# Will this change to a Trainium2 kernel pass its check?

The kernel runs 3 model parts in a row (pe, gru, lumina) on the 8 cores of one Trainium2 chip. It is written with Tile and Bass and kept as a source tree under src/, which a build step joins into one file. The check builds it, runs it in the instruction-level simulator with the race detector on, and compares the outputs with a reference. The source before the change passes.

## The change

~~~diff
--- a/src/pe/attention.py
+++ b/src/pe/attention.py
@@ -21,7 +21,7 @@
     if n == 0:
         s.ht.wait(nc.tensor, 10)
     if n == 1:
-        s.t1.wait(nc.tensor, max(count(turns, "dve", "kq", m) for m in (1, 2)))
+        s.t1.wait(nc.tensor, max(count(turns, "dve", "kq", m) for m in (2, 4)))
     q = slice(BLOCKS[b], BLOCKS[b] + Q)
     for kt in range(2):
         j = 2 * (n % PER) + kt
@@ -40,7 +40,7 @@
     if n % PER == 0:
         s.nd.wait(nc.tensor, 2 * b - 2)
     if n in (0, PER):
-        s.nk.wait(nc.tensor, count(turns, "dve", "XY", 4 if n == 0 else 1))
+        s.nk.wait(nc.tensor, count(turns, "dve", "XY", 6 if n == 0 else 3))
     s.vv.wait(nc.tensor, min(n + 1, 5))
     for kt in range(2):
         j = 2 * (n % PER) + kt
--- a/src/pe/config.py
+++ b/src/pe/config.py
@@ -6,5 +6,5 @@
 FIRST = 512
 G, E = 96, 64
 STEPS, SEQ = 6, 16
-GROUPS = {"K": ((0, 256), (256, 512), (768, 512)), "Q": ((0, 512), (512, 256), (768, 512))}
+GROUPS = {"K": ((0, 256), (256, 512), (768, 256), (1024, 256)), "Q": ((0, 256), (256, 512), (768, 512))}
 
--- a/src/pe/front.py
+++ b/src/pe/front.py
@@ -7,19 +7,20 @@
 def names(op, *numbers):
     return " ".join(f"{op}{n}" for n in numbers)
 LAST = attention.PER * len(attention.BLOCKS)
-PE = """H6 M H14 T0 H7 T1 H6 T2 B K0 T3 T4 x0 V0 Q0 T5 c0 c1 T6 c2 c3 K1 T7 T8 c4 c5 y0 T9 x1 k0 q0 V1 K2 k1 V2 x2 k2
-        s0 V3 s1 s2 w0 V4 s3 w1 Q1 s4 w2 s5 w3 y1 s6 w4 Q2a q1 s7 w5 Q2b s8 w6 s9 w7 y2 s10 w8 s11 w9 q2
-        """ + " ".join(f"s{n + 2} w{n}" for n in range(10, LAST - 2)) + f" w{LAST - 2} w{LAST - 1}"
-ACT = "T0 T1 W T2 B K0 T3 T4 V0 Q0 T5 c0 c1 T6 c2 c3 K1 T7 T8 c4 c5 T9 V1 K2 V2 e0 V3 e1 e2 V4 e3 Q1 e4 e5 e6 e7 Q2 " + names("e", *range(8, LAST))
-DVE = """S0 G0 N0 S1 G1 S2 N1 G2 A W N2 S3 G3 S4 N3 G4 S5 N4 G5 x0 S6 N5 G6 X0 S7 N6 G7 S8 N7 G8 S9 N8 G9 y0 N9
-         x1 Y0 X1 k0 q0 x2 X2 Z0 k1 k2 y1 Y1 Z1 q1 d0 y2 Y2 Z2 q2 d1 d2 d3 d4"""
-POOL = "R0 R1 R2 R3 R4 D0 R5 D1 R6 D2 R7 D3 R8 R9 D4 D5"
+PE = """H14 T0 H3 c0 c1 H3 T1 H3 c2 H3 T2 B K0 T3 Q0 c3 c4 c5 T4 x0 V0 T5 V1 T6 K1 T7 T8 y0 K2 T9 x1 k0 q0
+        x2 K3 V2a x3 V2b k1 k2 k3 s0 Q1a V3a s1 s2 w0 Q1b s3 w1 V3b y1 q1 s4 w2 V4 w3 s5 w4 s6 w5 Q2a s7 s8 w6 Q2b
+        s9 w7 s10 w8 y2 s11 w9 s12 w10 q2 s13 w11
+        """ + " ".join(f"s{n + 2} w{n}" for n in range(12, LAST - 2)) + f" w{LAST - 2} w{LAST - 1}"
+ACT = "T0 c0 c1 T1 c2 W T2 B K0 T3 Q0 c3 c4 c5 T4 V0 T5 V1 T6 K1 T7 T8 K2 T9 K3 V2 e0 e1 e2 Q1 e3 V3 e4 V4 e5 e6 e7 Q2 " + names("e", *range(8, LAST))
+DVE = """S0 G0 N0 S1 G1 S2 N1 G2 A W N2 S3 G3 S4 N3 G4 x0 S5 N4 G5 X0 S6 N5 G6 S7 N6 G7 S8 N7 G8 S9 N8 G9 y0 N9
+         x1 Y0 x2 X1 k0 x3 X2 q0 X3 Z0 k1 k2 k3 y1 q1 Y1 Z1 f0 d0 f1 y2 f2 Y2 Z2 q2 f3 d1 f4 f5 d2 f6 f7 d3 d4"""
+POOL = "R0 D0 D1 R1 D2 R2 D3 D4 R3 D5 R4 R5 R6 R7 R8 R9"
 TURNS = Turns(pe=PE, act=ACT, dve=DVE)
 UNIT = {"K": 0, "Q": 1, "k": 0, "q": 1, "x": 0, "y": 1, "X": 0, "Y": 1}
 def section(tc, a, t, k, ins, stream):
     nc, tk = tc.nc, {}
     s = Sems(tc, "pf", own="ws fg fin", pe="bm tr ct pj rt nr pv st2 po fl qt", act="be ht cs qb vv ex ln qs",
-             dve="vec st ag hr t1 qc ro sq nk kb bd cl fm rc nd", pool="ve rs wo cd bz")
+             dve="vec st ag hr t1 qc ro sq nk kb bd cl fm rc nd wo", pool="ve rs cd bz")
     def pe(order):
         for op, i, part in steps(order):
             m = 2 * i + UNIT.get(op, 0)
@@ -36,7 +37,7 @@
             elif op == "c":
                 qkv.table_block(nc, a, t, k, s, i)
             elif op == "V":
-                qkv.values(nc, a, t, s, TURNS, i)
+                qkv.values(nc, a, t, s, i, part)
             elif op in "KQ":
                 qkv.project(nc, a, t, s, TURNS, m, part)
             elif op in "sw":
@@ -80,6 +81,8 @@
                 qkv.bound(nc, t, s, TURNS, i)
             elif op == "d":
                 attention.divide(nc, a, t, k, s, i)
+            elif op == "f":
+                proj.fold_scale(nc, t, s, stream, tk, i)
             else:
                 qkv.combine(nc, a, t, s, TURNS, m)
     def pool(order):
@@ -94,22 +97,24 @@
     with tc.tile_critical(name="pe_front", done=done):
         tk.update(l_load.cond(nc, t, ins, stream))
         tk.update(load.first(nc, t, ins, stream))
+        load.tables(nc, t, ins, stream, tk, nc.gpsimd, 0)
+        pe("H6 M")
+        mod.silu(nc, a, t, s)
+        nc.scalar.preload_act_table_set("natural_log_exp_and_others")
+        load.tables(nc, t, ins, stream, tk, nc.scalar, 1)
         tk.update(load.second(nc, t, s, ins, stream, tk))
         tk.update(l_load.modulation(nc, t, ins, stream))
         tk.update(load.rows(nc, t, ins, stream))
         s.bz.up(nc.gpsimd.memset(t["bvrow"][:, :], 0.0))
         pool(POOL)
         pe(PE)
-        mod.silu(nc, a, t, s)
-        nc.scalar.preload_act_table_set("natural_log_exp_and_others")
         act(ACT)
         dve(DVE)
         attention.report(nc, a, t, s)
         s.vv.wait(nc.sync, 5)
-        s.ro.wait(nc.sync, 6)
+        s.ro.wait(nc.sync, 7)
         tk["w_mod"].append(l_load.w_mod(nc, t, ins, stream, 2))
         tk["w_down"] = load.down(nc, t, ins, stream, 1)
-        proj.fold_scale(nc, t, s, stream, tk, qkv.count(TURNS, "dve", "kq", 4))
         close(nc, a, s, done, "dve act pe pool", [(s.fg, ["flag", "send"])])
     return tk
 
--- a/src/pe/ln_a.py
+++ b/src/pe/ln_a.py
@@ -13,17 +13,17 @@
     b_a, one = t["gb_a"][:, 1, :], t["ones"][0:1, 0:1]
     for m in range(2):
         for ch in range(c.K):
-            pe.matmul(a.bank(5, 1, at=m), lhsT=t["wraw"][:, m, ch, :], rhs=b_a[:, ch : ch + 1], start=ch == 0, stop=False)
-        pe.matmul(a.bank(5, 1, at=m), lhsT=t["braw"][:, m, :], rhs=one, start=False, stop=True)
-    row = a.bank(5, 128, rows=slice(0, 1), at=64)
+            pe.matmul(a.bank(6, 1, at=m), lhsT=t["wraw"][:, m, ch, :], rhs=b_a[:, ch : ch + 1], start=ch == 0, stop=False)
+        pe.matmul(a.bank(6, 1, at=m), lhsT=t["braw"][:, m, :], rhs=one, start=False, stop=True)
+    row = a.bank(6, 128, rows=slice(0, 1), at=64)
     for ch in range(c.K):
         pe.matmul(row, lhsT=b_a[:, ch : ch + 1], rhs=t["wraw"][:, 2, ch, :], start=ch == 0, stop=False)
     s.bm.up(pe.matmul(row, lhsT=one, rhs=t["braw"][:, 2, :], start=False, stop=True))
 def store_biases(nc, a, t, s):
     s.bm.wait(nc.scalar, 1)
     s.bz.wait(nc.scalar, 1)
-    nc.scalar.copy(t["beff"][:, 0:2], a.bank(5, 2))
-    s.be.up(nc.scalar.copy(t["bvrow"][0:1, :], a.bank(5, 128, rows=slice(0, 1), at=64)))
+    nc.scalar.copy(t["beff"][:, 0:2], a.bank(6, 2))
+    s.be.up(nc.scalar.copy(t["bvrow"][0:1, :], a.bank(6, 128, rows=slice(0, 1), at=64)))
 def scale_weights(nc, t, s, stream, tk, eng, chunks):
     s.vec.wait(eng, 1)
     for ticket in tk["w"]:
--- a/src/pe/load.py
+++ b/src/pe/load.py
@@ -13,8 +13,6 @@
         if i in weights:
             m, name = weights[i]
             k["w"].append(stream.load(sp, t["wraw"][:, m, :, :], ins[name].rearrange("(p j) n -> p j n", j=8)))
-        if i in (4, 5):
-            k["cs"] += rope.load(stream, sp, ins[("pe_cos", "pe_sin")[i - 4]], t["csrow"], i - 4, ((0, 4), (512, 4), (1024, 2)))
     k["gb"] = [stream.load(act, t["gb_a"][:, j, :], ins[name].rearrange("(p j) -> p j", j=8)) for j, name in enumerate(("pe_g_a", "pe_b_a"))]
     k["b"] = [stream.load(act, t["braw"][:, j, :], ins[name][:].partition_broadcast(1)) for j, name in enumerate(("pe_b_q", "pe_b_k", "pe_b_v"))]
     return k
@@ -24,6 +22,8 @@
         nc.sync.dma_start(out=t["xo_g"][16 * s : 16 * s + 16, :], in_=g[s, bass.ds(pid * 16, 16), :])
     for n in range(2):
         nc.sync.dma_start(out=t["xo_e"][64 * n : 64 * n + 64, :], in_=ins["pe_x"][bass.ds(pid * 64, 64), 512 * n : 512 * n + 512])
+def tables(nc, t, ins, stream, tk, queue, j):
+    tk["cs"] += rope.load(stream, queue, ins[("pe_cos", "pe_sin")[j]], t["csrow"], j, ((0, 4), (512, 4), (1024, 2)))
 def second(nc, t, s, ins, stream, tk):
     k = {}
     for ticket in tk["w"] + tk["cs"] + tk["gb"] + tk["b"]:
--- a/src/pe/proj.py
+++ b/src/pe/proj.py
@@ -7,12 +7,10 @@
     return t["bc_" + own][0 : OWN[own], i + 1 if own == "g" else i, :]
 def place(a, own, n=0):
     return a.bank(n, rows=slice(0, 96)) if own == "g" else a.bank(2)
-def fold_scale(nc, t, s, stream, tk, ready):
-    s.ro.wait(nc.gpsimd, ready)
-    stream.need(nc.gpsimd, tk["ls_a"])
-    for ch in range(c.K):
-        stream.need(nc.gpsimd, tk["w_o"][ch // 4])
-        s.wo.up(nc.gpsimd.tensor_tensor(out=t["w_o"][:, ch, :], in0=t["w_o"][:, ch, :], in1=t["bc_g"][:, 0, :], op=ALU.mult))
+def fold_scale(nc, t, s, stream, tk, ch):
+    stream.need(nc.vector, tk["ls_a"])
+    stream.need(nc.vector, tk["w_o"][ch // 4])
+    s.wo.up(nc.vector.tensor_tensor(out=t["w_o"][:, ch, :], in0=t["w_o"][:, ch, :], in1=t["bc_g"][:, 0, :], op=ALU.mult))
 def prepare(nc, t, s, stream, tk):
     for ticket in (tk["b_o"], tk["ls_a"]):
         stream.need(nc.vector, ticket)
--- a/src/pe/qkv.py
+++ b/src/pe/qkv.py
@@ -5,8 +5,11 @@
 ALU = mybir.AluOpType
 AX = mybir.AxisListType
 OPS = ("KQ", "kq", "xy", "XY")
-BANK = (2, 3, 2, 6, 2, 7)
-TURN_BANK = (4, 5, 4, 6, 7, 7)
+BANK = (2, 3, 2, 3, 7, 6, 2)
+TURN_BANK = (4, 5, 4, 7, 5, 6, 7)
+BEFORE = {2: ("XY", 0), 3: ("XY", 1), 6: ("XY", 2)}
+TURN_BEFORE = {2: ("kq", 0), 4: ("kq", 1), 6: ("XY", 4), 3: ("kq", 6), 5: ("XY", 5)}
+V_BANK = 6
 def unit(m):
     name = "Q" if m % 2 else "K"
     return (0 if m % 2 else 1), *c.GROUPS[name][m // 2], name
@@ -26,7 +29,6 @@
     j, at, w, tile = block(x)
     s.cd.wait(nc.tensor, x + 1)
     s.cs.wait(nc.tensor, x - 1)
-    s.be.wait(nc.tensor, 1)
     for n in range(w):
         last = nc.tensor.transpose(a.bank_bf(4 + x % 2, 128, at=128 * n), t["csdup"][:, j, tile + n, :], k.ident)
     s.ct.up(last)
@@ -35,13 +37,16 @@
     s.ct.wait(nc.scalar, x + 1)
     out = t[("cosT", "sinT")[j]][:, at : at + 128 * w].rearrange("q (p n) -> q p n", n=w)
     s.cs.up(nc.scalar.copy(out, a.bank_bf(4 + x % 2, 128 * w).rearrange("q (n p) -> q p n", n=w)))
+def freed(nc, s, turns, by):
+    if by:
+        ops, m = by
+        (s.nk if ops == "XY" else s.t1).wait(nc.tensor, count(turns, "dve", ops, m))
 def project(nc, a, t, s, turns, m, part=""):
     col, at, n, _ = unit(m)
     s.ws.wait(nc.tensor, 8)
     s.ht.wait(nc.tensor, (at + n) // 128)
-    if m in (2, 4):
-        s.nk.wait(nc.tensor, count(turns, "dve", "XY", m - 2))
-    s.vv.wait(nc.tensor, {3: 5, 5: 4}.get(m, 0))
+    freed(nc, s, turns, BEFORE.get(m))
+    s.vv.wait(nc.tensor, 5 if m == 5 else 0)
     for ch in range(4 if part == "b" else 0, 4 if part == "a" else c.K):
         last = nc.tensor.matmul(a.bank(BANK[m], n), lhsT=t["wqkv"][:, col, ch, :], rhs=t["hT"][:, ch, at : at + n], start=ch == 0, stop=ch == c.K - 1, skip_group_check=True)
     if part != "a":
@@ -55,12 +60,7 @@
     col, at, n, _ = unit(m)
     s.qb.wait(nc.tensor, count(turns, "act", "KQ", m))
     s.cs.wait(nc.tensor, 6)
-    if m == 2:
-        s.t1.wait(nc.tensor, count(turns, "dve", "kq", 0))
-    elif m == 4:
-        s.vv.wait(nc.tensor, 2)
-    elif m in (3, 5):
-        s.nk.wait(nc.tensor, count(turns, "dve", "XY", m))
+    freed(nc, s, turns, TURN_BEFORE.get(m))
     s.rt.up(nc.tensor.matmul(a.bank(TURN_BANK[m], n), lhsT=k.rot, rhs=t["qk0"][:, col, at : at + n], start=True, stop=True, skip_group_check=True))
 def combine(nc, a, t, s, turns, m):
     col, at, n, name = unit(m)
@@ -74,7 +74,7 @@
     s.qc.wait(nc.vector, turn)
     s.ro.up(nc.vector.tensor_tensor(out=t[name][:, cols], in0=q, in1=tmp, op=ALU.add))
 MARGIN = 1 + 1 / 64
-K_ALL, Q_UNITS, OTHER, BIAS, LARGER = 3, 4, 8, 11, 14
+K_ALL, Q_UNITS, OTHER, BIAS, LARGER = 4, 5, 8, 11, 14
 def square(nc, t, s, turns, m):
     col, at, n, _ = unit(m)
     q = t["qk0"][:, col, at : at + n]
@@ -97,28 +97,27 @@
     first = K_ALL if u == 0 else Q_UNITS + u
     n = Q_UNITS + u + 1 - first
     if u == 0:
-        s.nk.wait(v, max(count(turns, "dve", "XY", m) for m in (0, 2, 4)))
-        step(v.tensor_reduce(out=x[:, K_ALL : K_ALL + 1], in_=x[:, 0:3], axis=AX.X, op=ALU.max))
+        s.nk.wait(v, max(count(turns, "dve", "XY", m) for m in (0, 2, 4, 6)))
+        step(v.tensor_reduce(out=x[:, K_ALL : K_ALL + 1], in_=x[:, 0:K_ALL], axis=AX.X, op=ALU.max))
     for h in range(2):
         last = v.tensor_copy(x[64 * h : 64 * h + 64, OTHER : OTHER + n], x[64 - 64 * h : 128 - 64 * h, first : first + n])
     step(last)
     step(v.tensor_tensor(out=x[:, LARGER + 2 - n : LARGER + 2], in0=x[:, first : first + n], in1=x[:, OTHER : OTHER + n], op=ALU.max))
     s.bd.up(v.tensor_scalar(x[:, BIAS + u : BIAS + u + 1], x[:, LARGER + 1 : LARGER + 2], x[:, LARGER : LARGER + 1], -c.SCALE * c.HEAD / 2 * MARGIN, ALU.add, ALU.mult))
-def values(nc, a, t, s, turns, v):
-    if v == 3:
-        s.t1.wait(nc.tensor, count(turns, "dve", "kq", 4))
+def values(nc, a, t, s, v, part=""):
     s.ws.wait(nc.tensor, 8)
     s.ht.wait(nc.tensor, 2 * v + 2)
     s.be.wait(nc.tensor, 1)
-    s.vv.wait(nc.tensor, v - 1)
-    for i in range(2):
-        ps = a.bank(6 + v % 2, 128, at=128 * i)
+    s.vv.wait(nc.tensor, v)
+    for i in {"": (0, 1), "a": (0,), "b": (1,)}[part]:
+        ps = a.bank(V_BANK, 128, at=128 * i)
         for ch in range(c.K):
             nc.tensor.matmul(ps, lhsT=t["hT"][:, ch, 128 * (2 * v + i) : 128 * (2 * v + i) + 128], rhs=t["wqkv"][:, 2, ch, :], start=ch == 0, stop=False)
         last = nc.tensor.matmul(ps, lhsT=t["ones"][:, :], rhs=t["bvrow"][:, :], start=False, stop=True)
-    s.pv.up(last)
+    if part != "a":
+        s.pv.up(last)
 def store_values(nc, a, t, s, v):
     s.pv.wait(nc.scalar, v + 1)
     out = t["V"][:, 2 * v : 2 * v + 2, :].rearrange("p n (x d) -> p n x d", x=3)[:, :, 0::2, :]
-    s.vv.up(nc.scalar.copy(out, a.bank(6 + v % 2, 256).rearrange("p (n x d) -> p n x d", n=2, x=2)))
+    s.vv.up(nc.scalar.copy(out, a.bank(V_BANK, 256).rearrange("p (n x d) -> p n x d", n=2, x=2)))
 
~~~

## Review

The diff rewrites the PE, ACT, DVE and POOL order strings and the setup calls in src/pe/front.py. Which operation does each letter start, and on which engine?

~~~text
$ cat -n src/pe/front.py | sed -n '1,80p'
1	from src.common.sems import Sems, close
2	from src.common.turns import Turns, steps
3	from src.common.warm import warm
4	from src.lumina import load as l_load
5	from src.lumina import mod
6	from src.pe import attention, attention_true_max, ln_a, load, proj, qkv
7	def names(op, *numbers):
8	    return " ".join(f"{op}{n}" for n in numbers)
9	LAST = attention.PER * len(attention.BLOCKS)
10	PE = """H6 M H14 T0 H7 T1 H6 T2 B K0 T3 T4 x0 V0 Q0 T5 c0 c1 T6 c2 c3 K1 T7 T8 c4 c5 y0 T9 x1 k0 q0 V1 K2 k1 V2 x2 k2
11	        s0 V3 s1 s2 w0 V4 s3 w1 Q1 s4 w2 s5 w3 y1 s6 w4 Q2a q1 s7 w5 Q2b s8 w6 s9 w7 y2 s10 w8 s11 w9 q2
12	        """ + " ".join(f"s{n + 2} w{n}" for n in range(10, LAST - 2)) + f" w{LAST - 2} w{LAST - 1}"
13	ACT = "T0 T1 W T2 B K0 T3 T4 V0 Q0 T5 c0 c1 T6 c2 c3 K1 T7 T8 c4 c5 T9 V1 K2 V2 e0 V3 e1 e2 V4 e3 Q1 e4 e5 e6 e7 Q2 " + names("e", *range(8, LAST))
14	DVE = """S0 G0 N0 S1 G1 S2 N1 G2 A W N2 S3 G3 S4 N3 G4 S5 N4 G5 x0 S6 N5 G6 X0 S7 N6 G7 S8 N7 G8 S9 N8 G9 y0 N9
15	         x1 Y0 X1 k0 q0 x2 X2 Z0 k1 k2 y1 Y1 Z1 q1 d0 y2 Y2 Z2 q2 d1 d2 d3 d4"""
16	POOL = "R0 R1 R2 R3 R4 D0 R5 D1 R6 D2 R7 D3 R8 R9 D4 D5"
17	TURNS = Turns(pe=PE, act=ACT, dve=DVE)
18	UNIT = {"K": 0, "Q": 1, "k": 0, "q": 1, "x": 0, "y": 1, "X": 0, "Y": 1}
19	def section(tc, a, t, k, ins, stream):
20	    nc, tk = tc.nc, {}
21	    s = Sems(tc, "pf", own="ws fg fin", pe="bm tr ct pj rt nr pv st2 po fl qt", act="be ht cs qb vv ex ln qs",
22	             dve="vec st ag hr t1 qc ro sq nk kb bd cl fm rc nd", pool="ve rs wo cd bz")
23	    def pe(order):
24	        for op, i, part in steps(order):
25	            m = 2 * i + UNIT.get(op, 0)
26	            if op == "M":
27	                mod.turn_cond(nc, a, t, k, s, stream, tk)
28	            elif op == "T":
29	                ln_a.transpose(nc, a, t, k, s, i)
30	            elif op == "B":
31	                ln_a.biases(nc, a, t, s, stream, tk)
32	            elif op == "H":
33	                warm(nc, a, t, i, 7)
34	            elif op in "xy":
35	                qkv.norms(nc, a, t, k, s, TURNS, m)
36	            elif op == "c":
37	                qkv.table_block(nc, a, t, k, s, i)
38	            elif op == "V":
39	                qkv.values(nc, a, t, s, TURNS, i)
40	            elif op in "KQ":
41	                qkv.project(nc, a, t, s, TURNS, m, part)
42	            elif op in "sw":
43	                (attention.scores if op == "s" else attention.weigh)(nc, a, t, s, TURNS, i)
44	            else:
45	                qkv.rotate(nc, a, t, k, s, TURNS, m)
46	    def act(order):
47	        for op, i, _ in steps(order):
48	            if op == "W":
49	                ln_a.scale_weights(nc, t, s, stream, tk, nc.scalar, range(4))
50	            elif op == "T":
51	                ln_a.evacuate(nc, a, t, s, i)
52	            elif op == "B":
53	                ln_a.store_biases(nc, a, t, s)
54	            elif op == "c":
55	                qkv.store_block(nc, a, t, s, i)
56	            elif op == "V":
57	                qkv.store_values(nc, a, t, s, i)
58	            elif op == "e":
59	                attention.exponentials(nc, a, t, s, i)
60	            else:
61	                qkv.add_bias(nc, a, t, s, TURNS, 2 * i + UNIT[op])
62	    def dve(order):
63	        for op, i, _ in steps(order):
64	            m = 2 * i + UNIT.get(op, 0)
65	            if op == "S":
66	                ln_a.stats(nc, t, s, stream, tk, i)
67	            elif op == "G":
68	                ln_a.aggregate(nc, t, s, i)
69	            elif op == "N":
70	                ln_a.normalize(nc, t, s, i)
71	            elif op == "A":
72	                ln_a.gain(nc, t, s, stream, tk)
73	            elif op == "W":
74	                ln_a.scale_weights(nc, t, s, stream, tk, nc.vector, range(4, 8))
75	            elif op in "xy":
76	                qkv.square(nc, t, s, TURNS, m)
77	            elif op in "XY":
78	                qkv.maximum(nc, a, t, s, TURNS, m)
79	            elif op == "Z":
80	                qkv.bound(nc, t, s, TURNS, i)
~~~

The read showed the letter map, for instance c to qkv.table_block and qkv.store_block, V to qkv.values, W to ln_a.scale_weights; the setup block starts after line 80 and was not printed. This read, from the diff's hunks in src/pe/qkv.py, asks which bank each PE write takes and which semaphore each copy waits for.

~~~text
$ cat -n src/pe/qkv.py | sed -n '1,80p'
1	from concourse import mybir
2	from src.common import rope
3	from src.pe import config as c
4	AF = mybir.ActivationFunctionType
5	ALU = mybir.AluOpType
6	AX = mybir.AxisListType
7	OPS = ("KQ", "kq", "xy", "XY")
8	BANK = (2, 3, 2, 6, 2, 7)
9	TURN_BANK = (4, 5, 4, 6, 7, 7)
10	def unit(m):
11	    name = "Q" if m % 2 else "K"
12	    return (0 if m % 2 else 1), *c.GROUPS[name][m // 2], name
13	def group(name, row):
14	    return 2 * max(g for g, (at, _) in enumerate(c.GROUPS[name]) if at <= row) + (name == "Q")
15	def count(turns, engine, ops, m):
16	    return turns(engine, ops, ops[m % 2], m // 2)
17	def duplicate(nc, t, s, stream, tk, x):
18	    stream.need(nc.gpsimd, tk["cs"][x])
19	    j, _, w, tile = block(x)
20	    for h in range(2):
21	        last = rope.duplicate(nc, t["csrow"], t["csdup"], slice(tile, tile + w), j, h)
22	    s.cd.up(last)
23	def block(x):
24	    return x // 3, *((0, 4, 0), (512, 4, 4), (1024, 2, 8))[x % 3]
25	def table_block(nc, a, t, k, s, x):
26	    j, at, w, tile = block(x)
27	    s.cd.wait(nc.tensor, x + 1)
28	    s.cs.wait(nc.tensor, x - 1)
29	    s.be.wait(nc.tensor, 1)
30	    for n in range(w):
31	        last = nc.tensor.transpose(a.bank_bf(4 + x % 2, 128, at=128 * n), t["csdup"][:, j, tile + n, :], k.ident)
32	    s.ct.up(last)
33	def store_block(nc, a, t, s, x):
34	    j, at, w, _ = block(x)
35	    s.ct.wait(nc.scalar, x + 1)
36	    out = t[("cosT", "sinT")[j]][:, at : at + 128 * w].rearrange("q (p n) -> q p n", n=w)
37	    s.cs.up(nc.scalar.copy(out, a.bank_bf(4 + x % 2, 128 * w).rearrange("q (n p) -> q p n", n=w)))
38	def project(nc, a, t, s, turns, m, part=""):
39	    col, at, n, _ = unit(m)
40	    s.ws.wait(nc.tensor, 8)
41	    s.ht.wait(nc.tensor, (at + n) // 128)
42	    if m in (2, 4):
43	        s.nk.wait(nc.tensor, count(turns, "dve", "XY", m - 2))
44	    s.vv.wait(nc.tensor, {3: 5, 5: 4}.get(m, 0))
45	    for ch in range(4 if part == "b" else 0, 4 if part == "a" else c.K):
46	        last = nc.tensor.matmul(a.bank(BANK[m], n), lhsT=t["wqkv"][:, col, ch, :], rhs=t["hT"][:, ch, at : at + n], start=ch == 0, stop=ch == c.K - 1, skip_group_check=True)
47	    if part != "a":
48	        s.pj.up(last)
49	def add_bias(nc, a, t, s, turns, m):
50	    col, at, n, _ = unit(m)
51	    s.be.wait(nc.scalar, 1)
52	    s.pj.wait(nc.scalar, count(turns, "pe", "KQ", m))
53	    s.qb.up(nc.scalar.activation(t["qk0"][:, col, at : at + n], a.bank(BANK[m], n), AF.Identity, bias=t["beff"][:, col : col + 1]))
54	def rotate(nc, a, t, k, s, turns, m):
55	    col, at, n, _ = unit(m)
56	    s.qb.wait(nc.tensor, count(turns, "act", "KQ", m))
57	    s.cs.wait(nc.tensor, 6)
58	    if m == 2:
59	        s.t1.wait(nc.tensor, count(turns, "dve", "kq", 0))
60	    elif m == 4:
61	        s.vv.wait(nc.tensor, 2)
62	    elif m in (3, 5):
63	        s.nk.wait(nc.tensor, count(turns, "dve", "XY", m))
64	    s.rt.up(nc.tensor.matmul(a.bank(TURN_BANK[m], n), lhsT=k.rot, rhs=t["qk0"][:, col, at : at + n], start=True, stop=True, skip_group_check=True))
65	def combine(nc, a, t, s, turns, m):
66	    col, at, n, name = unit(m)
67	    cols, turn = slice(at, at + n), count(turns, "dve", "kq", m)
68	    q, tmp = t["qk0"][:, col, cols], t["rope_tmp"][:, turn % 2, 0:n]
69	    s.cs.wait(nc.vector, 6)
70	    s.ro.wait(nc.vector, turn - 2)
71	    s.rt.wait(nc.vector, count(turns, "pe", "kq", m))
72	    s.t1.up(nc.vector.tensor_tensor(out=tmp, in0=a.bank(TURN_BANK[m], n), in1=t["sinT"][:, cols], op=ALU.mult))
73	    s.qc.up(nc.vector.tensor_tensor(out=q, in0=q, in1=t["cosT"][:, cols], op=ALU.mult))
74	    s.qc.wait(nc.vector, turn)
75	    s.ro.up(nc.vector.tensor_tensor(out=t[name][:, cols], in0=q, in1=tmp, op=ALU.add))
76	MARGIN = 1 + 1 / 64
77	K_ALL, Q_UNITS, OTHER, BIAS, LARGER = 3, 4, 8, 11, 14
78	def square(nc, t, s, turns, m):
79	    col, at, n, _ = unit(m)
80	    q = t["qk0"][:, col, at : at + n]
~~~

Lines 25 to 37 showed that table_block writes banks 4 and 5 and loses its wait for be, the only wait there on bias copies; norms was not printed. The hazards are a bank 4/5 reader before c0, the bank 6/7 owners, the nk and t1 counts, and a queue deadlock at f0. Which functions across src/ place data in PSUM, at which bank?

~~~text
$ grep -rnE '(bank|bank_bf|bank_f)\(|def (turn_cond|silu|warm)' src
src/pe/proj.py:9:    return a.bank(n, rows=slice(0, 96)) if own == "g" else a.bank(2)
src/pe/proj.py:30:                pe.matmul(a.bank(2, rows=slice(64 * f, 64 * f + 64)), lhsT=t["ones"][0:1, 0:64], rhs=t["lb_o"][:, 512 * f : 512 * f + 512], start=False, stop=False, skip_group_check=True)
src/pe/proj.py:37:                last = nc.tensor.matmul(a.bank(2, rows=slice(64 * f, 64 * f + 64)), lhsT=t["recv"][:, ch, c.G :], rhs=t["w_o"][:, ch, 512 * f : 512 * f + 512], start=False, stop=ch == 7, skip_group_check=True)
src/pe/mlp.py:17:    ps = a.bank(UP_BANKS[m % 4], 160)
src/pe/mlp.py:23:    s.ge.up(nc.scalar.activation(t["hid"][:, m, :], a.bank(UP_BANKS[m % 4], 160), AF.Gelu_apprx_tanh, bias=t["vec"][:, 16 + m : 17 + m]))
src/pe/mlp.py:28:        last = nc.tensor.matmul(a.bank(2 + n, rows=slice(0, 96)), lhsT=t["hid"][:, m, 0:96], rhs=t["w_down"][:, m, 512 * n : 512 * n + 512], start=i == 0, stop=i == M - 1)
src/pe/mlp.py:32:        last = nc.tensor.matmul(a.bank(6, rows=slice(64 * n, 64 * n + 64)), lhsT=t["hid"][:, i, 96:160], rhs=t["w_down"][:, i, 512 * n : 512 * n + 512], start=i == 0, stop=i == M - 1)
src/pe/mlp.py:40:    s.fy.up(nc.vector.tensor_tensor(out=tmp, in0=a.bank(2 + n if own == "g" else 6, rows=rows), in1=bc(t, own, "ls_m")[:, cols], op=ALU.mult))
src/pe/attention_true_max.py:20:                ps = a.bank(h, w)
src/pe/attention_true_max.py:26:            ps = a.bank_bf(4 + h, 128, rows=row)
src/pe/attention_true_max.py:37:                nc.tensor.matmul(a.bank(pair + h, Q, at=Q * kt), lhsT=t["K"][head(h), 128 * j : 128 * j + 128], rhs=t["Q"][head(h), q], start=True, stop=False)
src/pe/attention_true_max.py:38:                nc.tensor.matmul(a.bank(pair + h, Q, at=Q * kt), lhsT=t["ones"][row, :], rhs=t["nmT"][row, :], start=False, stop=True)
src/pe/attention_true_max.py:40:        nc.scalar.activation(p, a.bank(pair, 1024), AF.Exp, scale=c.SCALE)
src/pe/attention_true_max.py:44:                nc.tensor.matmul(a.bank(bank, Q, at=Q * h), lhsT=t["V"][:, j, 64 * h : 64 * h + 128], rhs=p[:, 512 * h + Q * kt : 512 * h + Q * kt + Q],
src/pe/attention_true_max.py:48:        nc.vector.reciprocal(rc, a.bank(bank, Q, rows=head(1 - h), at=Q * h))
src/pe/attention_true_max.py:50:        attend.weigh(nc, out, cut(a.bank(bank, Q, rows=head(h), at=Q * h)), cut(rc))
src/pe/ln_m.py:12:    s.vt.up(nc.tensor.transpose(a.bank_bf(3, 48, at=64), t["vrow"][:, :], k.ident[0:48, 0:48]))
src/pe/ln_m.py:15:    s.vec.up(nc.scalar.copy(t["vec"][:, :], a.bank_bf(3, 48, at=64)))
src/pe/ln_m.py:34:    s.fm.up(norm.fold_mix(nc, a.bank(3, 2), k.mix2, mv(t, "e")))
src/pe/ln_m.py:37:    s.fo.up(nc.vector.tensor_copy(mv(t, "e"), a.bank(3, 2)))
src/pe/ln_m.py:55:            ps = a.bank_bf(4 + ch // 5, 96, at=128 * (ch % 5))
src/pe/ln_m.py:62:            last = nc.tensor.transpose(a.bank_bf(3 - j // 2, 128, at=128 * (j % 2)), h[:, 128 * j : 128 * j + 128], k.ident)
src/pe/ln_m.py:77:            scale(nc, t, s, eng, ch, t["h2T"][:, ch, 0:96], a.bank_bf(4 + ch // 5, 96, at=128 * (ch % 5)))
src/pe/ln_m.py:81:                scale(nc, t, s, eng, 4 * f + j, t["h2T"][:, 4 * f + j, 96:160], a.bank_bf(3 - j // 2, 64, at=128 * (j % 2) + 64 * f))
src/pe/ln_a.py:16:            pe.matmul(a.bank(5, 1, at=m), lhsT=t["wraw"][:, m, ch, :], rhs=b_a[:, ch : ch + 1], start=ch == 0, stop=False)
src/pe/ln_a.py:17:        pe.matmul(a.bank(5, 1, at=m), lhsT=t["braw"][:, m, :], rhs=one, start=False, stop=True)
src/pe/ln_a.py:18:    row = a.bank(5, 128, rows=slice(0, 1), at=64)
src/pe/ln_a.py:25:    nc.scalar.copy(t["beff"][:, 0:2], a.bank(5, 2))
src/pe/ln_a.py:26:    s.be.up(nc.scalar.copy(t["bvrow"][0:1, :], a.bank(5, 128, rows=slice(0, 1), at=64)))
src/pe/ln_a.py:55:    ps, h = a.bank_bf(i % 2), t[f"hrow{i % 3}"]
src/pe/ln_a.py:61:    ps = a.bank_bf(i % 2).rearrange("p (c r) -> p c r", c=c.K)
src/pe/attention.py:29:            last = nc.tensor.matmul(a.bank(pair_of(n) + h, Q, at=Q * kt), lhsT=t["K"][head(h), 128 * j : 128 * j + 128], rhs=t["Q"][head(h), q], start=True, stop=True, skip_group_check=True)
src/pe/attention.py:36:    s.ex.up(nc.scalar.activation(t["PT"][:, n % 3, :], a.bank(pair_of(n), 1024), AF.Exp, bias=t["ksm"][:, BIAS + u : BIAS + u + 1], scale=c.SCALE))
src/pe/attention.py:48:            last = nc.tensor.matmul(a.bank(2 + b % 2, Q, at=Q * h), lhsT=t["V"][:, j, 64 * h : 64 * h + 128], rhs=t["PT"][:, n % 3, 512 * h + Q * kt : 512 * h + Q * kt + Q],
src/pe/attention.py:63:        s.cl.up(v.tensor_scalar(cl[head(h)], a.bank(bank, Q, rows=head(1 - h), at=Q * h), FLOOR, None, ALU.max))
src/pe/attention.py:79:        s.nd.up(attend.weigh(nc, out, cut(a.bank(bank, Q, rows=head(h), at=Q * h)), cut(rc[head(h)])))
src/pe/attention.py:87:    s.fl.up(nc.tensor.matmul(a.bank(0, 128, rows=slice(0, 1)), lhsT=t["fm"][:, 5:6], rhs=k.ident32[:, :], start=True, stop=True))
src/pe/attention.py:92:    s.fm.up(v.tensor_reduce(out=t["fm"][0:1, 6:7], in_=a.bank(0, 128, rows=slice(0, 1)), axis=AX.X, op=ALU.min))
src/pe/qkv.py:31:        last = nc.tensor.transpose(a.bank_bf(4 + x % 2, 128, at=128 * n), t["csdup"][:, j, tile + n, :], k.ident)
src/pe/qkv.py:37:    s.cs.up(nc.scalar.copy(out, a.bank_bf(4 + x % 2, 128 * w).rearrange("q (n p) -> q p n", n=w)))
(124 lines in all)
~~~

The list stops at 40 of 124 lines: transposes T take banks 0 and 1, biases bank 5, scores pair_of(n), weigh banks 2 and 3; mod and warm were not shown. turn_cond and silu, called in the front.py hunk, now come closely before c0. Which bank do they share, and who reads it under which wait?

~~~text
$ grep -rnE . src/lumina/mod.py
1:from concourse import mybir
2:from src.common import exchange
3:from src.common.arena import F32
4:from src.lumina import config as c
5:AF = mybir.ActivationFunctionType
6:ALU = mybir.AluOpType
7:def turn_cond(nc, a, t, k, s, stream, tk):
8:    stream.need(nc.tensor, tk["cond"])
9:    s.qt.up(nc.tensor.transpose(a.bank_bf(6, 12), t["lvrow"][:, :], k.ident[0:12, 0:12]))
10:def silu(nc, a, t, s):
11:    s.qt.wait(nc.scalar, 1)
12:    s.qs.up(nc.scalar.activation(t["condb"][:, :], a.bank_bf(6, 12), AF.Silu))
13:def product(nc, a, t, s, stream, tk, chunks):
14:    for ch in chunks:
15:        stream.need(nc.tensor, tk["w_mod"][ch // 4])
16:        for n in range(3):
17:            last = nc.tensor.matmul(a.bank(7, c.W, rows=slice(32 * n, 32 * n + 1)), lhsT=t["condb"][:, ch : ch + 1], rhs=t["w_mod"][:, ch, c.W * n : c.W * n + c.W], start=ch == 0, stop=False)
18:def bias(nc, a, t, s, stream, tk):
19:    for n in range(3):
20:        row = slice(32 * n, 32 * n + 1)
21:        stream.need(nc.tensor, tk["b_mod"][n])
22:        last = nc.tensor.matmul(a.bank(7, c.W, rows=row), lhsT=t["ones"][row, 0:1], rhs=t["bmod"][row, :], start=False, stop=True)
23:    s.mb.up(last)
24:def store(nc, a, t, s):
25:    s.mb.wait(nc.scalar, 1)
26:    for n in range(3):
27:        row = slice(32 * n, 32 * n + 1)
28:        s.mv.up(nc.scalar.copy(t["modv"][row, :], a.bank(7, c.W, rows=row)))
29:def gather(tc, t):
30:    every = tc.nc.dram_tensor("mod_all", [8, 3, c.W], F32)
31:    exchange.gather(tc, every[:, :, :], t["modv"][0:65:32, :], "R p f -> S R p f")
32:    return every[:, :, :]
33:def columns(nc, a, t, k, s, stream, ticket):
34:    stream.need(nc.tensor, ticket)
35:    s.mt.up(nc.tensor.transpose(a.bank(0, 72), t["modrow"][:, :], k.ident32[0:72, 0:72]))
36:def store_columns(nc, a, t, s):
37:    s.mt.wait(nc.vector, 1)
38:    ps = a.bank(0, 72)
39:    nc.vector.tensor_copy(t["modT"][:, :], ps)
40:    nc.vector.tensor_copy(t["modb"][:, :], ps)
(41 lines in all)
~~~

The print showed turn_cond writing bank 6 at mod.py line 9 and silu reading it at line 12; biases moves to bank 6 in src/pe/ln_a.py, so a write after read arises there; warm was not shown. This read asks what the PE waits for before biases and transpose, and which tiles scale_weights and store_biases touch.

~~~text
$ cat -n src/pe/ln_a.py | sed -n '1,66p'
1	from concourse import mybir
2	from src.common import norm
3	from src.pe import config as c
4	AF = mybir.ActivationFunctionType
5	ALU = mybir.AluOpType
6	def gain(nc, t, s, stream, tk):
7	    stream.need(nc.vector, tk["gb"][0])
8	    s.vec.up(nc.vector.tensor_copy(t["gain"][:, :], t["gb_a"][:, 0, :]))
9	def biases(nc, a, t, s, stream, tk):
10	    pe = nc.tensor
11	    for ticket in [tk["gb"][1]] + tk["w"] + tk["b"]:
12	        stream.need(pe, ticket)
13	    b_a, one = t["gb_a"][:, 1, :], t["ones"][0:1, 0:1]
14	    for m in range(2):
15	        for ch in range(c.K):
16	            pe.matmul(a.bank(5, 1, at=m), lhsT=t["wraw"][:, m, ch, :], rhs=b_a[:, ch : ch + 1], start=ch == 0, stop=False)
17	        pe.matmul(a.bank(5, 1, at=m), lhsT=t["braw"][:, m, :], rhs=one, start=False, stop=True)
18	    row = a.bank(5, 128, rows=slice(0, 1), at=64)
19	    for ch in range(c.K):
20	        pe.matmul(row, lhsT=b_a[:, ch : ch + 1], rhs=t["wraw"][:, 2, ch, :], start=ch == 0, stop=False)
21	    s.bm.up(pe.matmul(row, lhsT=one, rhs=t["braw"][:, 2, :], start=False, stop=True))
22	def store_biases(nc, a, t, s):
23	    s.bm.wait(nc.scalar, 1)
24	    s.bz.wait(nc.scalar, 1)
25	    nc.scalar.copy(t["beff"][:, 0:2], a.bank(5, 2))
26	    s.be.up(nc.scalar.copy(t["bvrow"][0:1, :], a.bank(5, 128, rows=slice(0, 1), at=64)))
27	def scale_weights(nc, t, s, stream, tk, eng, chunks):
28	    s.vec.wait(eng, 1)
29	    for ticket in tk["w"]:
30	        stream.need(eng, ticket)
31	    for ch in chunks:
32	        out, w, g = t["wqkv"][:, :, ch, :], t["wraw"][:, :, ch, :], t["gain"][:, ch : ch + 1]
33	        if eng is nc.scalar:
34	            s.ws.up(eng.activation(out, w, AF.Copy, scale=g))
35	        else:
36	            s.ws.up(eng.tensor_scalar(out, w, g, None, ALU.mult))
37	def stats(nc, t, s, stream, tk, i):
38	    stream.need(nc.vector, tk["x", i])
39	    raw = t["raw"][:, i % 2, :]
40	    for j in range(2):
41	        s.st.up(nc.vector.bn_stats(out=raw[:, 6 * j : 6 * j + 6], in_=t["x"][:, i, 512 * j : 512 * j + 512]))
42	def aggregate(nc, t, s, i):
43	    s.st.wait(nc.vector, 2 * i + 2)
44	    s.ag.up(nc.vector.bn_aggr(out=t["mv"][:, i, :], in_=t["raw"][:, i % 2, :]))
45	def rstd(nc, t, k, s, i):
46	    s.ag.wait(nc.gpsimd, i + 1)
47	    s.rs.up(norm.rstd(nc, t["mv"][:, i, 1:2], t["rs"][:, i : i + 1], k.mhalf[:, 0:1], c.EPS, s.ve))
48	def normalize(nc, t, s, i):
49	    s.rs.wait(nc.vector, i + 1)
50	    s.tr.wait(nc.vector, i - 2)
51	    s.hr.up(norm.normalize(nc, t[f"hrow{i % 3}"][:, :], t["x"][:, i, :], t["mv"][:, i, 0:1], t["rs"][:, i : i + 1]))
52	def transpose(nc, a, t, k, s, i):
53	    s.hr.wait(nc.tensor, i + 1)
54	    s.ht.wait(nc.tensor, i - 1)
55	    ps, h = a.bank_bf(i % 2), t[f"hrow{i % 3}"]
56	    for ch in range(c.K):
57	        last = nc.tensor.transpose(ps[:, 128 * ch : 128 * ch + 128], h[:, ch :: c.K], k.ident)
58	    s.tr.up(last)
59	def evacuate(nc, a, t, s, i):
60	    s.tr.wait(nc.scalar, i + 1)
61	    ps = a.bank_bf(i % 2).rearrange("p (c r) -> p c r", c=c.K)
62	    s.ht.up(nc.scalar.copy(t["hT"][:, :, 128 * i : 128 * i + 128], ps))
~~~

The lines show biases waiting for load tickets and for none of the semaphores in s; silu stands ahead of store_block 0 on ACT, and c2, ahead of B, waits cs 1, which closes bank 6. Evacuate uses banks 0 and 1. Still open are the bytes of the rope tables written earlier, and w_o, now scaled on DVE. Where do these tiles and wo appear?

~~~text
$ grep -rnE 'csrow|csdup|cosT|rope_tmp|"w_o"|bc_g|\.wo\b|"xo_g"|def warm|def need' src
src/pe/proj.py:14:        stream.need(nc.gpsimd, tk["w_o"][ch // 4])
src/pe/proj.py:15:        s.wo.up(nc.gpsimd.tensor_tensor(out=t["w_o"][:, ch, :], in0=t["w_o"][:, ch, :], in1=t["bc_g"][:, 0, :], op=ALU.mult))
src/pe/proj.py:19:    s.pp.up(nc.vector.tensor_tensor(out=t["lb_o"][:, :], in0=t["bc_g"][0:1, 0, :], in1=t["b_o"][:, :], op=ALU.mult))
src/pe/proj.py:34:            last = nc.tensor.matmul(place(a, own, n), lhsT=t["recv"][:, ch, 0 : c.G], rhs=t["w_o"][:, ch, 512 * n : 512 * n + 512], start=False, stop=ch == 7, skip_group_check=True)
src/pe/proj.py:37:                last = nc.tensor.matmul(a.bank(2, rows=slice(64 * f, 64 * f + 64)), lhsT=t["recv"][:, ch, c.G :], rhs=t["w_o"][:, ch, 512 * f : 512 * f + 512], start=False, stop=ch == 7, skip_group_check=True)
src/pe/plan.py:11:    "csrow": ("A", 62464, (128, 2, 10, 32), BF),
src/pe/plan.py:15:    "w_o": ("C", 0, (128, 8, 1024), BF),
src/pe/plan.py:27:    "cosT": ("D", 4096, (128, 1280), BF),
src/pe/plan.py:31:    "csdup": ("D", 19456, (128, 2, 10, 128), BF),
src/pe/plan.py:37:    "rope_tmp": ("D", 32768, (128, 2, 512), BF),
src/pe/plan.py:45:    "xo_g": ("D", 39936, (96, 1024), BF),
src/pe/plan.py:47:    "bc_g": ("D", 43008, (128, 3, 1024), BF),
src/pe/load.py:17:            k["cs"] += rope.load(stream, sp, ins[("pe_cos", "pe_sin")[i - 4]], t["csrow"], i - 4, ((0, 4), (512, 4), (1024, 2)))
src/pe/load.py:24:        nc.sync.dma_start(out=t["xo_g"][16 * s : 16 * s + 16, :], in_=g[s, bass.ds(pid * 16, 16), :])
src/pe/load.py:34:    k["w_o"] = [stream.load(nc.sync, t["w_o"][:, 4 * m : 4 * m + 4, :], w_o[:, 4 * m : 4 * m + 4, :]) for m in range(2)]
src/pe/load.py:41:    return stream.load(nc.sync, t["bc_g"][:, j, :], ins[BC[j]][:].partition_broadcast(128))
src/pe/load.py:47:        k["bc_e"].append(stream.load(nc.sync, t["bc_e"][64 * n : 64 * n + 64, :, :], t["bc_g"][64 * n : 64 * n + 64, 1:3, 512 * n : 512 * n + 512]))
src/pe/qkv.py:21:        last = rope.duplicate(nc, t["csrow"], t["csdup"], slice(tile, tile + w), j, h)
src/pe/qkv.py:31:        last = nc.tensor.transpose(a.bank_bf(4 + x % 2, 128, at=128 * n), t["csdup"][:, j, tile + n, :], k.ident)
src/pe/qkv.py:36:    out = t[("cosT", "sinT")[j]][:, at : at + 128 * w].rearrange("q (p n) -> q p n", n=w)
src/pe/qkv.py:68:    q, tmp = t["qk0"][:, col, cols], t["rope_tmp"][:, turn % 2, 0:n]
src/pe/qkv.py:73:    s.qc.up(nc.vector.tensor_tensor(out=q, in0=q, in1=t["cosT"][:, cols], op=ALU.mult))
src/common/warm.py:1:def warm(nc, a, t, n, bank=7, times=4):
src/common/stream.py:18:    def need(self, engine, ticket):
src/common/rope.py:1:def load(stream, queue, source, csrow, j, blocks):
src/common/rope.py:5:        tickets.append(stream.load(queue, csrow[:, j, tile : tile + w, :], src))
src/common/rope.py:8:def duplicate(nc, csrow, out, tiles, j, h):
src/common/rope.py:11:    return nc.gpsimd.tensor_copy(dst, csrow[:, j, tiles, :].unsqueeze(3).broadcast_to([128, n, 32, 2]))
src/build.py:175:    def needs(a, b, seen):  # whether loading a needs b loaded first
src/lumina/tables.py:7:            last = rope.duplicate(nc, t["lcs"], t["lcsdup"], slice(0, 2), j, h)
src/lumina/tables.py:13:            last = rope.transpose(nc, t["lcsdup"], j, n, 2, n, k.ident, a.bank(2, 256, at=256 * j))
src/lumina/plan.py:11:    "lcsdup": ("C", 14336, (128, 2, 2, 128), BF),
~~~

The grep showed the tiles in src/pe/plan.py: csdup in region D at 19456, cosT at 4096, w_o in C at 0, bc_g in D at 43008; the only line with .wo, proj.py line 15, raises it. This read asks which tiles lie over csrow, csdup, cosT, sinT, w_o, bc_g, ksm and hrow.

~~~text
$ cat -n src/pe/plan.py | sed -n '1,75p'
1	from src.common.arena import BF, F32, I32
2	PLAN = {
3	    "x": ("A", 0, (128, 10, 1024), BF),
4	    "hT": ("A", 20480, (128, 8, 1280), BF),
5	    "wraw": ("A", 40960, (128, 3, 8, 128), BF),
6	    "wqkv": ("A", 47104, (128, 3, 8, 128), BF),
7	    "hrow0": ("A", 53248, (128, 1024), BF),
8	    "hrow1": ("A", 55296, (128, 1024), BF),
9	    "hrow2": ("D", 30720, (128, 1024), BF),
10	    "qk0": ("A", 57344, (128, 2, 1280), BF),
11	    "csrow": ("A", 62464, (128, 2, 10, 32), BF),
12	    "w_down": ("A", 0, (128, 32, 1024), BF),
13	    "w_up0": ("B", 0, (128, 8, 2048), BF),
14	    "w_up1": ("B", 32768, (128, 8, 2048), BF),
15	    "w_o": ("C", 0, (128, 8, 1024), BF),
16	    "vec": ("D", 3136, (128, 48), F32),
17	    "gain": ("D", 3328, (128, 8), F32),
18	    "gb_a": ("D", 3424, (128, 2, 8), BF),
19	    "mv": ("D", 3456, (128, 16, 2), F32),
20	    "rs": ("D", 3584, (128, 16), F32),
21	    "beff": ("D", 3648, (128, 4), F32),
22	    "raw": ("D", 3680, (128, 2, 12), F32),
23	    "ksm": ("D", 3360, (128, 16), F32),
24	    "fm": ("D", 3808, (128, 8), F32),
25	    "flag": ("D", 3840, (1, 1), I32),
26	    "fmx": ("D", 2912, (128, 2, 3), F32),
27	    "cosT": ("D", 4096, (128, 1280), BF),
28	    "sinT": ("D", 6656, (128, 1280), BF),
29	    "Q": ("D", 9216, (128, 1280), BF),
30	    "K": ("D", 11776, (128, 1280), BF),
31	    "csdup": ("D", 19456, (128, 2, 10, 128), BF),
32	    "V": ("D", 14336, (128, 10, 192), BF),
33	    "bvrow": ("D", 18176, (128, 128), BF),
34	    "braw": ("D", 28672, (1, 3, 128), BF),
35	    "sq0": ("D", 25600, (128, 512), BF),
36	    "sq1": ("D", 26624, (128, 512), BF),
37	    "rope_tmp": ("D", 32768, (128, 2, 512), BF),
38	    "PT": ("D", 19456, (128, 3, 1024), BF),
39	    "nmx": ("D", 27648, (128, 10, 2), BF),
40	    "nmT": ("D", 28160, (128, 256), BF),
41	    "rc": ("D", 30720, (128, 2, 256), F32),
42	    "cl": ("D", 61440, (128, 2, 256), F32),
43	    "send": ("D", 34816, (128, 8, 160), BF),
44	    "recv": ("D", 37376, (128, 8, 160), BF),
45	    "xo_g": ("D", 39936, (96, 1024), BF),
46	    "xo_e": ("D", 41984, (128, 512), BF),
47	    "bc_g": ("D", 43008, (128, 3, 1024), BF),
48	    "b_o": ("D", 49152, (1, 1024), BF),
49	    "bc_e": ("D", 53248, (128, 2, 512), BF),
50	    "xb_g": ("D", 55296, (96, 1024), F32),
51	    "xb_e": ("D", 59392, (128, 512), F32),
52	    "h2T": ("D", 61440, (128, 8, 160), BF),
53	    "ones": ("D", 64000, (128, 128), BF),
54	    "vrow": ("D", 64256, (48, 128), BF),
55	    "hid": ("D", 4096, (128, 32, 160), BF),
56	    "lb_o": ("D", 19456, (1, 1024), BF),
57	    "bb_g": ("D", 19456, (96, 1024), F32),
58	    "bb_e": ("D", 23552, (128, 512), F32),
59	    "h2_g": ("D", 25600, (96, 1024), BF),
60	    "h2_e": ("D", 27648, (128, 512), BF),
61	    "y_g": ("D", 28672, (96, 1024), BF),
62	    "y_e": ("D", 30720, (128, 512), BF),
63	}
~~~

The plan put csdup at D 19456 under PT and cosT at D 4096 under hid; csrow ends at 63744 in A under w_down, whose load waits ro and vv; phases of lumina tiles were not shown. This read, from the load.py hunk, asks which queue loads w_o, bc_g and tables and what each queue waits for ahead of them.

~~~text
$ cat -n src/pe/load.py | sed -n '1,60p'
1	from concourse import bass
2	from src.common import rope
3	from src.pe import config as c
4	VECS = (("pe_g_m", 0, 8), ("pe_b_m", 8, 8), ("pe_b_up", 16, 32))
5	BC = ("pe_ls_a", "pe_ls_m", "pe_b_down")
6	def first(nc, t, ins, stream):
7	    k = {"w": [], "cs": []}
8	    sp, act = nc.sync, nc.scalar
9	    x = ins["pe_x"].rearrange("(n p) d -> p n d", p=128)
10	    weights = {1: (1, "pe_w_k"), 2: (0, "pe_w_q"), 3: (2, "pe_w_v")}
11	    for i in range(c.TILES):
12	        k["x", i] = stream.load(sp, t["x"][:, i, :], x[:, i, :])
13	        if i in weights:
14	            m, name = weights[i]
15	            k["w"].append(stream.load(sp, t["wraw"][:, m, :, :], ins[name].rearrange("(p j) n -> p j n", j=8)))
16	        if i in (4, 5):
17	            k["cs"] += rope.load(stream, sp, ins[("pe_cos", "pe_sin")[i - 4]], t["csrow"], i - 4, ((0, 4), (512, 4), (1024, 2)))
18	    k["gb"] = [stream.load(act, t["gb_a"][:, j, :], ins[name].rearrange("(p j) -> p j", j=8)) for j, name in enumerate(("pe_g_a", "pe_b_a"))]
19	    k["b"] = [stream.load(act, t["braw"][:, j, :], ins[name][:].partition_broadcast(1)) for j, name in enumerate(("pe_b_q", "pe_b_k", "pe_b_v"))]
20	    return k
21	def own_rows(nc, t, ins, pid):
22	    g = ins["pe_x"][c.FIRST :, :].rearrange("(t s) d -> t s d", t=c.STEPS)
23	    for s in range(c.STEPS):
24	        nc.sync.dma_start(out=t["xo_g"][16 * s : 16 * s + 16, :], in_=g[s, bass.ds(pid * 16, 16), :])
25	    for n in range(2):
26	        nc.sync.dma_start(out=t["xo_e"][64 * n : 64 * n + 64, :], in_=ins["pe_x"][bass.ds(pid * 64, 64), 512 * n : 512 * n + 512])
27	def second(nc, t, s, ins, stream, tk):
28	    k = {}
29	    for ticket in tk["w"] + tk["cs"] + tk["gb"] + tk["b"]:
30	        stream.need(nc.sync, ticket)
31	    k["vec"] = [stream.load(nc.sync, t["vrow"][row : row + n, :], ins[name].rearrange("(c p) -> c p", p=128)) for name, row, n in VECS]
32	    k["ls_a"] = row(nc, t, ins, stream, 0)
33	    w_o, w_up = (ins[n].rearrange("(c p) n -> p c n", p=128) for n in ("pe_w_o", "pe_w_up"))
34	    k["w_o"] = [stream.load(nc.sync, t["w_o"][:, 4 * m : 4 * m + 4, :], w_o[:, 4 * m : 4 * m + 4, :]) for m in range(2)]
35	    for half in range(2):
36	        k["w_up", half] = [stream.load(nc.sync, t[f"w_up{half}"][:, 2 * m : 2 * m + 2, :], w_up[:, 2 * m : 2 * m + 2, 2048 * half : 2048 * half + 2048]) for m in range(4)]
37	    k["b_o"] = stream.load(nc.sync, t["b_o"][:, :], ins["pe_b_o"][:].partition_broadcast(1))
38	    s.hr.wait(nc.sync, c.TILES)
39	    return k
40	def row(nc, t, ins, stream, j):
41	    return stream.load(nc.sync, t["bc_g"][:, j, :], ins[BC[j]][:].partition_broadcast(128))
42	def rows(nc, t, ins, stream):
43	    k = {"bc": [row(nc, t, ins, stream, j) for j in (1, 2)], "bc_e": []}
44	    for n in range(2):
45	        for ticket in k["bc"]:
46	            stream.need(nc.sync, ticket)
47	        k["bc_e"].append(stream.load(nc.sync, t["bc_e"][64 * n : 64 * n + 64, :, :], t["bc_g"][64 * n : 64 * n + 64, 1:3, 512 * n : 512 * n + 512]))
48	    return k
49	def down(nc, t, ins, stream, part):
50	    w = ins["pe_w_down"].rearrange("(c p) n -> p c n", p=128)
51	    return [stream.load(nc.sync, t["w_down"][:, 4 * m : 4 * m + 4, :], w[:, 4 * m : 4 * m + 4, :]) for m in range(4 * part, 4 * part + 4)]
~~~

The print showed w_o and the ls_a row loaded on nc.sync after the needs of line 29, before hr; nothing there waits on an operation behind f0. The tables now leave nc.sync for gpsimd and scalar, three loads each. This read asks whether src/common/stream.py reuses semaphores between tickets, and whether a load from another queue can meet its wait.

~~~text
$ cat -n src/common/stream.py | sed -n '1,60p'
1	DEPTH = 12
2	class Stream:
3	    def __init__(self, tc):
4	        self.tc = tc
5	        self.rings = {}
6	        self.seen = {}
7	    def load(self, queue, out, in_):
8	        key = str(queue.engine)
9	        if key not in self.rings:
10	            self.rings[key] = [0, [self.tc.alloc_semaphore(f"load_{key.split('.')[-1]}_{i}") for i in range(DEPTH)]]
11	        ring = self.rings[key]
12	        turn, sem = ring[0] // DEPTH, ring[1][ring[0] % DEPTH]
13	        if turn:
14	            queue.wait_ge(sem, 16 * turn)
15	        queue.dma_start(out=out, in_=in_).then_inc(sem, 16)
16	        ring[0] += 1
17	        return sem, 16 * (turn + 1)
18	    def need(self, engine, ticket):
19	        sem, value = ticket
20	        key = (str(engine.engine), sem.num)
21	        if value > self.seen.get(key, 0):
22	            engine.wait_ge(sem, value)
23	            self.seen[key] = value
~~~

The stream holds a ring of 12 semaphores per queue and waits 16 * turn before reuse, so the tables' tickets stay apart; the room for a gpsimd ring was not shown. This read, from the qkv.py hunk that moves K_ALL and Q_UNITS, asks which bank norms writes, its waits, and which ksm columns maximum and bound use.

~~~text
$ cat -n src/pe/qkv.py | sed -n '78,126p'
78	def square(nc, t, s, turns, m):
79	    col, at, n, _ = unit(m)
80	    q = t["qk0"][:, col, at : at + n]
81	    s.qb.wait(nc.vector, count(turns, "act", "KQ", m))
82	    if m > 1:
83	        s.nr.wait(nc.vector, count(turns, "pe", "xy", m - 2))
84	    s.sq.up(nc.vector.tensor_tensor(out=t[f"sq{m % 2}"][:, 0:n], in0=q, in1=q, op=ALU.mult))
85	def norms(nc, a, t, k, s, turns, m):
86	    n = unit(m)[2]
87	    s.sq.wait(nc.tensor, count(turns, "dve", "xy", m))
88	    s.nr.up(nc.tensor.matmul(a.bank(BANK[m], n), lhsT=k.head_mean, rhs=t[f"sq{m % 2}"][:, 0:n], start=True, stop=True, skip_group_check=True))
89	def maximum(nc, a, t, s, turns, m):
90	    n, at = unit(m)[2], (Q_UNITS if m % 2 else 0) + m // 2
91	    s.nr.wait(nc.vector, count(turns, "pe", "xy", m))
92	    s.nk.up(nc.vector.tensor_reduce(out=t["ksm"][:, at : at + 1], in_=a.bank(BANK[m], n), axis=AX.X, op=ALU.max))
93	def bound(nc, t, s, turns, u):
94	    v, x = nc.vector, t["ksm"]
95	    s.nk.wait(v, count(turns, "dve", "XY", 2 * u + 1))
96	    step = lambda inst: s.kb.wait(v, s.kb.up(inst))
97	    first = K_ALL if u == 0 else Q_UNITS + u
98	    n = Q_UNITS + u + 1 - first
99	    if u == 0:
100	        s.nk.wait(v, max(count(turns, "dve", "XY", m) for m in (0, 2, 4)))
101	        step(v.tensor_reduce(out=x[:, K_ALL : K_ALL + 1], in_=x[:, 0:3], axis=AX.X, op=ALU.max))
102	    for h in range(2):
103	        last = v.tensor_copy(x[64 * h : 64 * h + 64, OTHER : OTHER + n], x[64 - 64 * h : 128 - 64 * h, first : first + n])
104	    step(last)
105	    step(v.tensor_tensor(out=x[:, LARGER + 2 - n : LARGER + 2], in0=x[:, first : first + n], in1=x[:, OTHER : OTHER + n], op=ALU.max))
106	    s.bd.up(v.tensor_scalar(x[:, BIAS + u : BIAS + u + 1], x[:, LARGER + 1 : LARGER + 2], x[:, LARGER : LARGER + 1], -c.SCALE * c.HEAD / 2 * MARGIN, ALU.add, ALU.mult))
107	def values(nc, a, t, s, turns, v):
108	    if v == 3:
109	        s.t1.wait(nc.tensor, count(turns, "dve", "kq", 4))
110	    s.ws.wait(nc.tensor, 8)
111	    s.ht.wait(nc.tensor, 2 * v + 2)
112	    s.be.wait(nc.tensor, 1)
113	    s.vv.wait(nc.tensor, v - 1)
114	    for i in range(2):
115	        ps = a.bank(6 + v % 2, 128, at=128 * i)
116	        for ch in range(c.K):
117	            nc.tensor.matmul(ps, lhsT=t["hT"][:, ch, 128 * (2 * v + i) : 128 * (2 * v + i) + 128], rhs=t["wqkv"][:, 2, ch, :], start=ch == 0, stop=False)
118	        last = nc.tensor.matmul(ps, lhsT=t["ones"][:, :], rhs=t["bvrow"][:, :], start=False, stop=True)
119	    s.pv.up(last)
120	def store_values(nc, a, t, s, v):
121	    s.pv.wait(nc.scalar, v + 1)
122	    out = t["V"][:, 2 * v : 2 * v + 2, :].rearrange("p n (x d) -> p n x d", x=3)[:, :, 0::2, :]
123	    s.vv.up(nc.scalar.copy(out, a.bank(6 + v % 2, 256).rearrange("p (n x d) -> p n x d", n=2, x=2)))
~~~

Norms writes BANK[m] after sq and maximum reads it; BEFORE and TURN_BEFORE each name the last reader of their bank; ksm columns 0 to 3, 4, 5 to 7 and 8 to 9 stay apart. This read, from the attention.py hunks, asks what pair_of and BLOCKS are and which counts scores, exponentials, weigh and divide wait for.

~~~text
$ cat -n src/pe/attention.py | sed -n '1,80p'
1	from concourse import mybir
2	from src.common import attend
3	from src.common.warm import warm
4	from src.pe import config as c
5	from src.pe.qkv import BIAS, count, group
6	AF = mybir.ActivationFunctionType
7	ALU = mybir.AluOpType
8	AX = mybir.AxisListType
9	BLOCKS = (0, 256, 512, 768, 1024)
10	Q, PER = 256, 5
11	FLOOR, UNSAFE = 2.0**-60, 2.0**-58
12	def head(h):
13	    return slice(64 * h, 64 * h + 64)
14	def pair_of(n):
15	    return (0, 4)[n % 2]
16	def scores(nc, a, t, s, turns, n):
17	    b = n // PER
18	    units = (group("Q", BLOCKS[b]), group("K", 256 * (n % PER)))
19	    s.ex.wait(nc.tensor, n - 1)
20	    s.ro.wait(nc.tensor, max(count(turns, "dve", "kq", m) for m in units))
21	    if n == 0:
22	        s.ht.wait(nc.tensor, 10)
23	    if n == 1:
24	        s.t1.wait(nc.tensor, max(count(turns, "dve", "kq", m) for m in (1, 2)))
25	    q = slice(BLOCKS[b], BLOCKS[b] + Q)
26	    for kt in range(2):
27	        j = 2 * (n % PER) + kt
28	        for h in range(2):
29	            last = nc.tensor.matmul(a.bank(pair_of(n) + h, Q, at=Q * kt), lhsT=t["K"][head(h), 128 * j : 128 * j + 128], rhs=t["Q"][head(h), q], start=True, stop=True, skip_group_check=True)
30	    s.st2.up(last)
31	def exponentials(nc, a, t, s, n):
32	    u = group("Q", BLOCKS[n // PER]) // 2
33	    s.bd.wait(nc.scalar, u + 1)
34	    s.st2.wait(nc.scalar, n + 1)
35	    s.po.wait(nc.scalar, n - 2)
36	    s.ex.up(nc.scalar.activation(t["PT"][:, n % 3, :], a.bank(pair_of(n), 1024), AF.Exp, bias=t["ksm"][:, BIAS + u : BIAS + u + 1], scale=c.SCALE))
37	def weigh(nc, a, t, s, turns, n):
38	    b = n // PER
39	    s.ex.wait(nc.tensor, n + 1)
40	    if n % PER == 0:
41	        s.nd.wait(nc.tensor, 2 * b - 2)
42	    if n in (0, PER):
43	        s.nk.wait(nc.tensor, count(turns, "dve", "XY", 4 if n == 0 else 1))
44	    s.vv.wait(nc.tensor, min(n + 1, 5))
45	    for kt in range(2):
46	        j = 2 * (n % PER) + kt
47	        for h in range(2):
48	            last = nc.tensor.matmul(a.bank(2 + b % 2, Q, at=Q * h), lhsT=t["V"][:, j, 64 * h : 64 * h + 128], rhs=t["PT"][:, n % 3, 512 * h + Q * kt : 512 * h + Q * kt + Q],
49	                                    start=j == 0 and h == 0, stop=j == c.TILES - 1, skip_group_check=True)
50	    s.po.up(last)
51	def slots(t, b, h):
52	    at = BLOCKS[b]
53	    if at < c.FIRST:
54	        return t["send"][head(h), at // 64 : at // 64 + 4, c.G :], lambda x: x.rearrange("p (r i) -> p r i", r=4)
55	    step = (at - c.FIRST) // 128
56	    out = t["send"][head(h), :, 0 : c.G].rearrange("p r (t i) -> p t r i", t=6)[:, step : step + 2, :, :]
57	    return out, lambda x: x.rearrange("p (t r i) -> p t r i", t=2, r=8)
58	def divide(nc, a, t, k, s, b):
59	    v, bank, last = nc.vector, 2 + b % 2, b + 1 == len(BLOCKS)
60	    s.po.wait(v, PER * b + PER)
61	    cl, rc = t["cl"][:, b % 2, :], t["rc"][:, b % 2, :]
62	    for h in range(2):
63	        s.cl.up(v.tensor_scalar(cl[head(h)], a.bank(bank, Q, rows=head(1 - h), at=Q * h), FLOOR, None, ALU.max))
64	    s.cl.wait(v, 2 * b + 2)
65	    s.fm.up(v.tensor_reduce(out=t["fm"][:, b : b + 1], in_=cl, axis=AX.X, op=ALU.min))
66	    if last:
67	        s.cl.wait(nc.scalar, 2 * b + 2)
68	        s.rc.wait(nc.scalar, b - 1)
69	        s.nd.wait(nc.scalar, 2 * b - 2)
70	        s.ln.wait(nc.scalar, s.ln.up(attend.log_sums(nc, cl, rc)))
71	        s.ln.up(attend.inverse(nc, rc))
72	        cross_minimum(nc, a, t, k, s)
73	        s.ln.wait(v, 2)
74	    else:
75	        s.rc.up(v.reciprocal(rc, cl))
76	        s.rc.wait(v, b + 1)
77	    for h in range(2):
78	        out, cut = slots(t, b, h)
79	        s.nd.up(attend.weigh(nc, out, cut(a.bank(bank, Q, rows=head(h), at=Q * h)), cut(rc[head(h)])))
80	def cross_minimum(nc, a, t, k, s):
~~~

The print gave pair_of as banks 0/1 and 4/5; s1's new counts name k1 and k2, the last turns of banks 4 and 5, and w0 and w5 name X3 and Y1. Two of the open hazards are how steps and Turns count Q1a with Q1b, and whether lvrow or condb lie under csdup or cosT. Which lines decide these?

~~~text
$ grep -rnE '"(lvrow|condb)": |def steps|class Turns|def __call__|split\(\)|isdigit|isalpha|yield|, part\b|!= "a"|\bops\b|re\.(match|findall|fullmatch)|load\(nc\.gpsimd|return sum|\.index\(' src
src/pe/proj.py:6:    i = ("ls_m", "b_down").index(name)
src/pe/front.py:24:        for op, i, part in steps(order):
src/pe/front.py:41:                qkv.project(nc, a, t, s, TURNS, m, part)
src/pe/load.py:49:def down(nc, t, ins, stream, part):
src/pe/qkv.py:15:def count(turns, engine, ops, m):
src/pe/qkv.py:16:    return turns(engine, ops, ops[m % 2], m // 2)
src/pe/qkv.py:38:def project(nc, a, t, s, turns, m, part=""):
src/pe/qkv.py:47:    if part != "a":
src/gru/drive.py:56:def turn(nc, a, part, k, start, stop):
src/common/consts.py:27:            return self.t["cst"][:, MATS.index(name), :]
src/common/consts.py:29:            return self.t["gmix"][:, FOLDS.index(name), :]
src/common/turns.py:1:def steps(program):
src/common/turns.py:2:    for step in program.split():
src/common/turns.py:4:        yield step[0], int(step[1 : len(step) - len(part)] or 0), part
src/common/turns.py:5:class Turns:
src/common/turns.py:8:    def __call__(self, engine, ops, op, number):
src/common/turns.py:10:        for o, i, part in self.programs[engine]:
src/common/turns.py:11:            if o in ops and part != "a":
src/common/sems.py:28:        for name in own.split():
src/common/sems.py:32:            for i, name in enumerate(names.split()):
src/common/sems.py:43:    for e in engines.split():
src/build.py:112:            self.edit(n.lineno, line.index(n.name.encode(), line.index(b"class " if isinstance(n, ast.ClassDef) else b"def ", n.col_offset) + 4), n.name, self.prefix + n.name)
src/lumina/plan.py:6:    "lvrow": ("D", 18688, (12, 128), BF),
src/lumina/plan.py:7:    "condb": ("D", 18944, (128, 12), BF),
~~~

The last lines closed both hazards: turns.py line 11 leaves part a out of a count, as line 47 of qkv.py does for pj; lvrow (18688) and condb (18944, 12 BF) end below csdup at 19456 and lie above sinT. Still open are semaphores for a gpsimd ring. Does the check agree that the kernel passes?

## Verdict

1. The change splits K into four units, moves tables to gpsimd and scalar, brings c0 to c5 forward, and gives new banks. 2. Bank 6: silu (mod.py line 12) reads it and biases now writes it; biases waits for tickets only (ln_a.py lines 9-21). c2 stands before B and waits cs 1 (qkv.py line 28), raised on ACT by store_block 0 behind silu. V0 waits be. 3. Banks 4 and 5: the lost be wait guarded the bias copy, now in bank 6; cs x - 1 guards the transposes, cs 6 the rotations. 4. Other reuse: K1, Q1, K3 wait X0, Y0, X1; k2, k3, q1, q2 wait q0, X2, k3, Y2; Q2 waits vv 5; s1 waits k1 and k2; w0 and w5 wait X3 and Y1. 5. Counts: PE, ACT and DVE keep the unit order K0 Q0 K1 K2 K3 Q1 Q2; turns.py line 11 skips part a. The nc.sync wait becomes ro 7, the full count. 6. Memory: ksm columns stay apart; lvrow and condb do not meet csdup, cosT or sinT. 7. Blocking: w_o loads (load.py line 34) precede the hr wait and need table tickets, of which those of the scalar queue follow silu and those of the gpsimd queue do not; f0 closes no cycle. 8. Open: twelve semaphores for a gpsimd ring (stream.py line 10), likely available. The heaviest risk, bank 6, is ordered, so the kernel likely passes.

Forecast: passes.

## The check

~~~text
tile_stack_pe_gru_lumina.py: 50 modules, 2192 lines
Relative error of output 0 in the simulator: 3.136e-03
Relative error of output 1 in the simulator: 4.563e-03
Relative error of output 2 in the simulator: 5.006e-03
1 passed
~~~

## What the pass rests on

The check passed with relative errors up to 5.006e-03, but does not show why. The guard that weighs most is likely line 24 of src/pe/attention.py, the t1 counts of k1 and k2 before s1 overwrites banks 4 and 5. How does the race detector decide: by overlap in simulated time or by order through semaphores?

~~~text
$ grep -rnE 'RaceCondition|race_detect|happens.before|vector.clock|potentially conflicting' lib/concourse
(library or docs, not printed)
~~~

The grep named RaceCondition, SemaphoreRace and PsumBankConflict at lines 41 to 54 of lib/concourse/race_detector.pyi, without the rule that picks them. This read asks what that stub says of PSUM bank conflicts and of accesses that only time, not a semaphore, keeps apart, to decide how k2's bank 5 would fail.

~~~text
$ cat -n lib/concourse/race_detector.pyi | sed -n '1,80p'
(library or docs, not printed)
~~~

The stub names, as one case of PsumBankConflict, accesses by two engines to the same quadrant of 32 partitions of one PSUM bank that nothing orders; it also speaks of the clock of an engine, carried by a remote DMA, so order counts likely weigh more than time. This patch keeps the new banks but counts t1 as before the change. Does s1 then meet k2's read of bank 5?

s1 writes banks 4 and 5. The t1 wait at src/pe/attention.py line 24 covers k1 (third turn, bank 4) and k2 (fourth turn, bank 5), whose DVE multiply reads the bank. With the old counts, q0 and k1, the wait ends at 3, like the ro wait for K1. Q1a and V3a ahead of s1 wait for Y0 and V2, which do not follow k2. DVE's read of bank 5 by k2 is then unordered with s1's matmuls, so the race detector should report a data race.

~~~diff
--- a/src/pe/attention.py
+++ b/src/pe/attention.py
@@ -21,7 +21,7 @@
     if n == 0:
         s.ht.wait(nc.tensor, 10)
     if n == 1:
-        s.t1.wait(nc.tensor, max(count(turns, "dve", "kq", m) for m in (2, 4)))
+        s.t1.wait(nc.tensor, max(count(turns, "dve", "kq", m) for m in (1, 2)))
     q = slice(BLOCKS[b], BLOCKS[b] + Q)
     for kt in range(2):
         j = 2 * (n % PER) + kt
~~~

The build should succeed and the simulator should stop with a data race, likely a PsumBankConflict or RaceCondition on bank 5 between a PE matmul of scores and the DVE tensor_tensor of combine at src/pe/qkv.py.

~~~text
tile_stack_pe_gru_lumina.py: 50 modules, 2192 lines
E   concourse.bass_interp.WorkerRaceCondition: Worker process crashed during simulation: 1 (exit code 1), 2 (exit code 1), 3 (exit code 1), 4 (exit code 1), 5 (exit code 1), 6 (exit code 1), 7 (exit code 1), 8 (exit code 1)
E   Worker 1 raised bass_rust.PsumBankConflict: PSUM bank conflict (core 0): DVE READ(banks45) and the earlier PE WRITE(banks45) both use PSUM bank 5, partitions 0-31, and nothing orders them: the earlier instruction is PE instruction #283 and engine DVE is only synchronized with PE instructions through #263. Two engines may not access one 2048-byte PSUM bank within the same 32-partition quadrant at the same time, reads included and whether or not their bytes overlap (here partitions 0-127 on PE and 0-127 on DVE): the bank is one single-ported RAM per partition and the hardware does not arbitrate. On trn2 the NEFF runs to completion and NRT reports TRAINIUM_NC_ERROR_TYPE_PSUM_COLLISION (NRT_EXEC_COMPLETED_WITH_ERR, code 1004), a colliding read can return corrupted data and a colliding Activation or DVE write is mostly dropped; measured for every pairing of a PE write, an Activation read or write and a DVE read or write in one block, clean across quadrants and across banks. Order the two with a semaphore wait, or put them on different banks. (neuron-cc's scheduler fences such pairs, i
E   Prior Instruction I-780 :  PE Matmult out=[dt.float32@banks45_set+512:[[1024, 128], [1, 256]]] in=[dt.bfloat16@timed_kernel/Q_132_set+81920:[[1280, 64], [1, 256]], dt.bfloat16@timed_kernel/K_133_set+82176:[[1280, 64], [1, 128]]] start_tensor_calc=True stop_tensor_calc=True tile_size=(64, 128) tile_position=(64, 0)  layer=timed_kernel
E   Current Instruction I-1340 : DVE TensorTensor wait:S[pe_4]>=4 out=[dt.bfloat16@timed_kernel/rope_tmp_140_set:[[1024, 128], [1, 256]]] in=[dt.float32@banks45_set+512:[[1024, 128], [1, 256]], dt.bfloat16@timed_kernel/sinT_131_set+768:[[1280, 128], [1, 256]]] op=AluOpType.mult  update:S[dve_4]++1 layer=timed_kernel
E   Prior WRITE AP: PhysicalAccessPattern(ap=[[1024, 128], [1, 256]], offset=512, dtype=dt.float32, dynamic_ap_info=None, memref='banks45', memsetref='banks45_set', shape_register=None, bass_ap=None)
E   Current READ AP: PhysicalAccessPattern(ap=[[1024, 128], [1, 256]], offset=512, dtype=dt.float32, dynamic_ap_info=None, memref='banks45', memsetref='banks45_set', shape_register=None, bass_ap=None)
E   Prior Instruction Traceback:
E     File "test_sim_stack_pe_gru_lumina.py", line 1161, in test_tile_stack_pe_gru_lumina
E       _rtest()
E     File "test_sim_stack_pe_gru_lumina.py", line 867, in test_tile_stack_pe_gru_lumina
E       _ret = tile_stack_pe_gru_lumina_kernel(tc, ins, outs)
E     File "src/main.py:8, in tile_stack_pe_gru_lumina_kernel
E       schedule__run(tc, ins, outs)
E     File "src/schedule.py:40, in schedule__run
E       tk, pid = common_exchange__scatter(tc, [(t["recv"][:, :, :], t["send"][:, :, :])], body=before_mix)
E     File "src/common/exchange.py:6, in common_exchange__scatter
E       made = body()
E     File "src/schedule.py:34, in before_mix
E       tk = pe_front__section(tc, a, t, k, ins, stream)
E     File "src/pe/front.py:110, in pe_front__section
E       pe(pe_front__PE)
E     File "src/pe/front.py:44, in pe
E       (pe_attention__scores if op == "s" else pe_attention__weigh)(nc, a, t, s, pe_front__TURNS, i)
E     File "src/pe/attention.py:29, in pe_attention__scores
E       last = nc.tensor.matmul(a.bank(pe_attention__pair_of(n) + h, pe_attention__Q, at=pe_attention__Q * kt), lhsT=t["K"][pe_attention__head(h), 128 * j : 128 * j + 128], rhs=t["Q"][pe_attention__head(h), q], start=True, stop=True, skip_group_check=True)
E   Current Instruction Traceback:
E     File "test_sim_stack_pe_gru_lumina.py", line 1161, in test_tile_stack_pe_gru_lumina
E       _rtest()
E     File "test_sim_stack_pe_gru_lumina.py", line 867, in test_tile_stack_pe_gru_lumina
E       _ret = tile_stack_pe_gru_lumina_kernel(tc, ins, outs)
E     File "src/main.py:8, in tile_stack_pe_gru_lumina_kernel
E       schedule__run(tc, ins, outs)
E     File "src/schedule.py:40, in schedule__run
E       tk, pid = common_exchange__scatter(tc, [(t["recv"][:, :, :], t["send"][:, :, :])], body=before_mix)
E     File "src/common/exchange.py:6, in common_exchange__scatter
E       made = body()
E     File "src/schedule.py:34, in before_mix
E       tk = pe_front__section(tc, a, t, k, ins, stream)
E     File "src/pe/front.py:112, in pe_front__section
E       dve(pe_front__DVE)
...
E       pe_qkv__combine(nc, a, t, s, pe_front__TURNS, m)
E     File "src/pe/qkv.py:72, in pe_qkv__combine
E       s.t1.up(nc.vector.tensor_tensor(out=tmp, in0=a.bank(pe_qkv__TURN_BANK[m], n), in1=t["sinT"][:, cols], op=pe_qkv__ALU.mult))
E   (The other workers' errors are in this exception's `raised`, and on stderr.)
1 failed
~~~

## Why

In the changed src/pe/qkv.py, TURN_BANK puts k1's rotation in bank 4 and k2's in bank 5. combine reads each on DVE and then raises t1; scores step s1 overwrites both banks. The wait at src/pe/attention.py line 24 counts k1 and k2, so s1 follows both reads. With q0 and k1 counted instead, the run stopped with PsumBankConflict on bank 5, between the matmul of attention.py line 29 and DVE's read at qkv.py line 72. That isolates this wait; the runs do not isolate the bank 6 order, the unit counts or the table queues. In the source before the change and in the version that passed, the t1 wait before s1 named the last rotations in banks 4 and 5; with k2 in bank 5 but left out of that wait, the run failed.

Read before the verdict: src/pe/front.py:1-80, src/pe/qkv.py:1-80, src/pe/ln_a.py:1-66, src/pe/plan.py:1-75, src/pe/load.py:1-60, src/common/stream.py:1-60, src/pe/qkv.py:78-126, src/pe/attention.py:1-80.
